# Will this change to a Trainium2 kernel pass its check?

The kernel runs 3 model parts in a row (switch, bloom560, glmedge) on the 8 cores of one Trainium2 chip. It is written with Tile and Bass and kept as a source tree under src/, which a build step joins into one file. The check builds it, runs it in the instruction-level simulator with the race detector on, and compares the outputs with a reference. The source before the change passes.

## The change

~~~diff
--- a/src/bloom560/attention.py
+++ b/src/bloom560/attention.py
@@ -1,16 +1,22 @@
+from src.bloom560.qkv import K, Q, TURNED, V, Projection
 from src.common.arena import BF
 from src.common.kernel import ACTF, ALU
 PHASES = ((0, 0), (1, 0), (0, 1), (1, 1))
 SLOTS = 4
-V = (slice(0, 128), slice(2, 130))
+ALL = (slice(0, 128), slice(2, 130))
 OWN = (slice(0, 64), slice(63, 127))
 SUM = (64, 127)
 class Phase:
-    def __init__(self, k, x, t):
-        self.k, self.x, self.t = k, x, t
+    def __init__(self, k, x, t, projections):
+        self.k, self.x, self.t, self.projections = k, x, t, projections
         self.h, self.c = PHASES[x]
         self.q, self.key = (k.a.qb2, k.a.kb2) if self.h else (k.a.qa2, k.a.ka2)
         self.tiles, self.keys = range(4 * self.c, 4 * self.c + 4), range(4 * self.c + 4)
+    def wait_for(self, *what):
+        for projection in self.projections[: self.c + 1]:
+            for m in what:
+                for counter, tick in projection.ticks[m]:
+                    counter.wait(self.k.nc.tensor, tick)
     def slot(self):
         s = self.t["s1"]
         self.t["s1"] += 1
@@ -20,6 +26,8 @@
         return s, self.k.a.bank(2 * (s % 2), 2)
     def score(self, i):
         k, a, nc = self.k, self.k.a, self.k.nc
+        if i == self.tiles[0]:
+            self.wait_for(Q, K)
         n, (s, out) = 128 * i + 128, self.slot()
         for x in range(0, n, 512):
             last = nc.tensor.matmul(out[:, x : min(n, x + 512)], self.q[:, 128 * i : 128 * i + 128], self.key[:, x : min(n, x + 512)], start=True, stop=True)
@@ -68,13 +76,15 @@
     def mix(self, j):
         k, a, nc, t, c = self.k, self.k.a, self.k.nc, self.t, self.c
         s, first = t[self.x, j], max(j, 4 * c)
-        if j == 0 and self.x >= 2:
-            k.act.wait(nc.tensor, t["sent", self.x - 2])
+        if j == 0:
+            self.wait_for(TURNED)
+            if self.x >= 2:
+                k.act.wait(nc.tensor, t["sent", self.x - 2])
         k.act.wait(nc.tensor, t["exp", s])
         for i in range(first, 4 * c + 4):
             out = a.bank(6 + self.x % 2)[:, 128 * (i - 4 * c) : 128 * (i - 4 * c) + 128]
             p = a.pt2[:, s % SLOTS, 128 * (i - first) : 128 * (i - first) + 128]
-            last = nc.tensor.matmul(out, p, a.v2[:, j, V[self.h]], start=j == 0 and i == first, stop=i == j, skip_group_check=True)
+            last = nc.tensor.matmul(out, p, a.v2[:, j, ALL[self.h]], start=j == 0 and i == first, stop=i == j, skip_group_check=True)
         t["mix", s] = t["mixed", self.x] = k.pe(last)
     def finish(self):
         k, a, nc, v, dve, bank = self.k, self.k.a, self.k.nc, self.k.nc.vector, self.k.dve, 6 + self.x % 2
@@ -88,7 +98,7 @@
         k.pe.wait(nc.scalar, k.pe(last))
         mix = a.mix2[64 * self.h : 64 * self.h + 64, :, 64 * self.c : 64 * self.c + 64].rearrange("p s (b j) -> p b s j", b=2)
         self.t["sent", self.x] = k.act(nc.scalar.copy(mix, turned.rearrange("p (b s j) -> p b s j", b=2, s=8)))
-def beside(one, two):
+def beside(one, two, steps={}, tail=()):
     todo = [] if two is None else list(two.keys)
     behind = None
     for i in range(4):
@@ -100,26 +110,35 @@
             if behind is not None:
                 two.mix(behind)
             behind = j
+        if i in steps:
+            steps[i]()
     if one is not None:
         one.terms()
+    if tail:
+        tail[0]()
     if two is not None:
         two.mix(behind)
     if one is not None:
         one.rows()
+    if tail:
+        tail[1]()
     if two is not None:
         two.finish()
-def attention(k, project):
-    nc, t = k.nc, {"s1": 0, "s2": 0}
-    phases = [Phase(k, x, t) for x in range(4)]
-    def wait(ticks):
-        for counter, tick in ticks.values():
-            counter.wait(nc.tensor, tick)
-    wait(project(0))
-    beside(phases[0], None)
-    beside(phases[1], phases[0])
-    phases[1].slot(), phases[1].slot()
-    wait(project(1))
-    beside(phases[2], phases[1])
+def attention(k, loads):
+    t = {"s1": 0, "s2": 0}
+    one, two = Projection(k, 0, (0, 1, 2, 3)), Projection(k, 1, (3, 1, 6, 6))
+    phases = [Phase(k, x, t, (one, two)) for x in range(4)]
+    one.project(K)
+    one.project(Q)
+    one.project(V)
+    beside(phases[0], None, steps={3: one.turn})
+    def keys():
+        two.project(K, one.ticks[K])
+        k.pe.wait(k.nc.sync, k.pe.n)
+        loads()
+    beside(phases[1], phases[0], tail=(keys, lambda: two.project(Q, one.ticks[TURNED])))
+    free = lambda: [(k.act, t["sent", 0])]
+    beside(phases[2], phases[1], steps={1: lambda: two.project(V, free()), 2: two.turn})
     beside(phases[3], phases[2])
     beside(None, phases[3])
 
--- a/src/bloom560/qkv.py
+++ b/src/bloom560/qkv.py
@@ -1,29 +1,32 @@
 from src.bloom560.config import KIN
 from src.common.arena import BF
 from src.common.kernel import ACTF, ALU, chain
-def project(k, c):
-    nc, a, pe, v, s = k.nc, k.a, k.pe, k.nc.vector, k.nc.scalar
-    z = (a.zall2_1 if c else a.zall2_0)[:].rearrange("p r k (b j) -> p k b r j", b=2)
-    cols, t = slice(512 * c, 512 * c + 512), {}
-    ticks = {}
-    for m in (1, 0, 2):
-        bank = a.bank(m)
-        ticks[m] = pe(chain(nc, bank.rearrange("p (b r j) -> p b r j", b=2, r=8), ((a.wqkv2[:, i, m, :], z[:, i, :, :, :]) for i in range(KIN))))
-        rows_a, rows_b = slice(0, 64), slice(64, 128)
-        pe.wait(s, ticks[m])
-        if m == 2:
-            vt_tick = k.act(s.activation(a.vt2[:, cols], bank, ACTF.Identity, bias=a.bias2[:, 2:3]))
-            continue
-        pe.wait(v, ticks[m])
-        tile_a, tile_b, bias, scale = (a.ka2, a.kb2, a.bias2[:, 1:2], 1.0) if m else (a.qa2, a.qb2, a.bias2[:, 0:1], 0.125)
-        first = a.bias2[rows_a, 1:2] if m else a.bias2[rows_a, 3:4]
-        t["kq"[m == 0] + "a"] = k.act, k.act(s.activation(tile_a[rows_a, cols], bank[rows_a, :], ACTF.Identity, bias=first, scale=scale))
-        t["kq"[m == 0] + "b"] = k.dve, k.dve(v.tensor_scalar(tile_b[rows_b, cols], bank[rows_b, :], bias[rows_b, :], scale, op0=ALU.add, op1=ALU.mult))
-    k.act.wait(nc.tensor, vt_tick)
-    vt = a.bank(3, dtype=BF)[:, 0:512]
-    for i in range(4):
-        last = nc.tensor.transpose(vt[:, 128 * i : 128 * i + 128], a.vt2[:, 512 * c + 128 * i : 512 * c + 128 * i + 128], a.ident[:])
-    pe.wait(s, pe(last))
-    t["v"] = k.act, k.act(s.copy(a.v2[:, 4 * c : 4 * c + 4, :].rearrange("p i (h e) -> p i h e", h=2)[:, :, :, 0:64], vt.rearrange("p (i h e) -> p i h e", i=4, h=2)))
-    return t
+Q, K, V, TURNED = range(4)
+class Projection:
+    def __init__(self, k, c, banks):
+        self.k, self.c, self.banks, self.ticks = k, c, banks, {}
+    def project(self, m, free=()):
+        k, a, c, nc, v, s = self.k, self.k.a, self.c, self.k.nc, self.k.nc.vector, self.k.nc.scalar
+        z = (a.zall2_1 if c else a.zall2_0)[:].rearrange("p r k (b j) -> p k b r j", b=2)
+        for counter, tick in free:
+            counter.wait(nc.tensor, tick)
+        cols, bank, head_a, head_b = slice(512 * c, 512 * c + 512), a.bank(self.banks[m]), slice(0, 64), slice(64, 128)
+        k.pe.wait(s, k.pe(chain(nc, bank.rearrange("p (b r j) -> p b r j", b=2, r=8), ((a.wqkv2[:, i, m, :], z[:, i, :, :, :]) for i in range(KIN)))))
+        if m == V:
+            self.ticks[V] = [(k.act, k.act(s.activation(a.vt2[:, cols], bank, ACTF.Identity, bias=a.bias2[:, 2:3])))]
+            return
+        k.pe.wait(v, k.pe.n)
+        tile_a, tile_b, scale, bias_a = (a.ka2, a.kb2, 1.0, a.bias2[:, 1:2]) if m == K else (a.qa2, a.qb2, 0.125, a.bias2[:, 3:4])
+        one = k.act(s.activation(tile_a[head_a, cols], bank[head_a, :], ACTF.Identity, bias=bias_a[head_a, :], scale=scale))
+        two = k.dve(v.tensor_scalar(tile_b[head_b, cols], bank[head_b, :], a.bias2[head_b, m : m + 1], scale, op0=ALU.add, op1=ALU.mult))
+        self.ticks[m] = [(k.act, one), (k.dve, two)]
+    def turn(self):
+        k, a, c, nc = self.k, self.k.a, self.c, self.k.nc
+        k.act.wait(nc.tensor, self.ticks[V][0][1])
+        vt = a.bank(self.banks[TURNED], dtype=BF)[:, 0:512]
+        for i in range(4):
+            last = nc.tensor.transpose(vt[:, 128 * i : 128 * i + 128], a.vt2[:, 512 * c + 128 * i : 512 * c + 128 * i + 128], a.ident[:])
+        k.pe.wait(nc.scalar, k.pe(last))
+        out = a.v2[:, 4 * c : 4 * c + 4, :].rearrange("p i (h e) -> p i h e", h=2)[:, :, :, 0:64]
+        self.ticks[TURNED] = [(k.act, k.act(nc.scalar.copy(out, vt.rearrange("p (i h e) -> p i h e", i=4, h=2))))]
 
--- a/src/bloom560/sections.py
+++ b/src/bloom560/sections.py
@@ -1,4 +1,4 @@
-from src.bloom560 import attention, front, load, mlp, outproj, prepare, qkv
+from src.bloom560 import attention, front, load, mlp, outproj, prepare
 from src.common.norm import LN_EXP
 from src.common.order import finished, section
 from src.common.warm import warm
@@ -19,7 +19,6 @@
         finished(k, k.dve, "z2t")
         prepare.pad(k)
 def attend(k):
-    nc = k.nc
     with section(
         k, "bloom_attention",
         pe="ps ident wqkv2 zall2_0 zall2_1 vt2 qa2 qb2 ka2 kb2 cc2 future pt2 v2 nat2 zeros",
@@ -28,25 +27,21 @@
         pool="strip3 odd3",
     ):
         glm_front.constants(k)
-        def project(c):
-            ticks = qkv.project(k, c)
-            if c:
-                k.pe.wait(nc.sync, k.pe.n)
-                load.load_up(k, (2, 7))
-                load.load_row_biases(k)
-                load.load_down(k, range(2, 5))
-            return ticks
-        warm(k, 3, 20)
-        attention.attention(k, project)
+        def loads():
+            load.load_up(k, (2, 7))
+            load.load_row_biases(k)
+            load.load_down(k, range(2, 6))
+        warm(k, 3, 16)
+        attention.attention(k, loads)
 def feed(k):
     nc = k.nc
     with section(
         k, "bloom_mlp",
         pe="ps zeros ones brow2 ident y0b got2 wo2 z3 h3t hid2 y1b odd3h " + " ".join(f"wu2_{i} wd2_{i}" for i in range(8)),
         act="ps mv2 shift2 z3 h3t gm2f bm2f hid2 cols y1b r3",
-        dve="ps st2 mv2 shift2 z3 h3t gm2f bm2f y1b junk3 r3 odd3 odd3r odd3h x4own strip3 own3 g3 g3f w3g w3u",
+        dve="ps st2 mv2 shift2 z3 h3t gm2f bm2f y1b junk3 r3 odd3 odd3r odd3h strip3 own3 g3 g3f w3g w3u",
     ):
-        late = load.load_down(k, (5, 6, 7))
+        late = load.load_down(k, (6, 7))
         gain = glm_load.load_gain(k)
         warm(k, 2, 12)
         ticks = outproj.project(k)
@@ -58,7 +53,10 @@
         k.pe.wait(nc.sync, k.pe.n)
         glm_load.load_down(k)
         nc.scalar.preload_act_table_set(LN_EXP)
-        glm_mlp.fold(k, loaded)
+        glm_mlp.fold(k, loaded, "gate", range(8))
+        glm_mlp.fold(k, loaded, "up", range(4))
         done = mlp.down(k, gelu, late)
         glm_front.turn(k, *glm_front.round_rows(k, done))
+        finished(k, k.dve, "x4own")
+        glm_mlp.fold(k, loaded, "up", range(4, 8))
 
--- a/src/common/exchange.py
+++ b/src/common/exchange.py
@@ -8,10 +8,14 @@
             inc = cc.remote_dma_broadcast_einops(out, in_, remote_sem=sem, local_sem=cc.sems[-1], **pattern)
             cc.wait_inc(sem, inc, acquire=[out])
             cc.wait_inc(cc.sems[-1], k.nc.gpsimd.remote_dma_broadcast_local_sem_inc, acquire_for_writing=[in_], block_collective=True)
-def to_rank0(k, tile, every, place, store):
+def on_rank0(k, work):
+    for arm in k.tc.SwitchCoreId([mybir.EngineType.SP], n=128):
+        if arm.logical % 8 == 0:
+            work()
+def to_rank0(k, tile, every, place):
     tc = k.tc
     with tc.collective(replica_groups=CORES, shared_outs=[every], sems=1, stream="outputs") as cc:
-        for arm in tc.SwitchCoreId([mybir.EngineType.Pool, mybir.EngineType.SP], n=128):
+        for arm in tc.SwitchCoreId([mybir.EngineType.Pool], n=128):
             rank = arm.logical % 8
             if rank:
                 peer = get_cc_xor_peer_info(arm.logical, rank, node_id_4=arm.node_id_4)
@@ -21,23 +25,23 @@
             cc.wait_entry_barrier(synchronizes=[])
             masks = [get_cc_xor_peer_info(arm.logical ^ r, r, node_id_4=arm.node_id_4).peer_dma_mask for r in range(1, 8)]
             cc.wait_inc(cc.sems[0], sum(mask.bit_count() for mask in masks), acquire=[every])
-            store()
 def rows_to_rank0(k, tile, every, out):
     sync, n = k.nc.sync, tile.shape[1]
     through_hbm = every is None
-    every = every if every is not None else k.nc.dram_tensor(f"{tile.display_name}_all", [8, 128, n], BF)
+    every = k.nc.dram_tensor(f"{tile.display_name}_all", [8, 128, n], BF) if through_hbm else every
     rows = out[:, :].rearrange("(b r j) f -> b j r f", b=4, r=8)
     def store():
         for b in range(4):
             sync.dma_start(out=rows[b, :, 0, :], in_=tile[32 * b : 32 * b + 32, :])
             part = every[1:, 32 * b : 32 * b + 32, :].rearrange("r j f -> j r f") if through_hbm else every[32 * b : 32 * b + 32, 1:, :]
             sync.dma_start(out=rows[b, :, 1:, :], in_=part)
-    place = (lambda rank: every[rank, :, :]) if through_hbm else (lambda rank: every[:, rank, :])
-    to_rank0(k, tile, every[:, :, :], place, store)
+    to_rank0(k, tile, every[:, :, :], (lambda rank: every[rank, :, :]) if through_hbm else (lambda rank: every[:, rank, :]))
+    return store
 def columns_to_rank0(k, tile, every, out):
     n = tile.shape[1]
     def store():
         k.nc.sync.dma_start(out=out[:, 0:n], in_=tile[:])
         k.nc.sync.dma_start(out=out[:, n:], in_=every[:, 1:, :].rearrange("p r f -> p (r f)"))
-    to_rank0(k, tile, every[:], lambda rank: every[:, rank, :], store)
+    to_rank0(k, tile, every[:], lambda rank: every[:, rank, :])
+    on_rank0(k, store)
 
--- a/src/glmedge/mlp.py
+++ b/src/glmedge/mlp.py
@@ -1,20 +1,21 @@
 from src.common.kernel import ACTF, ALU
 from src.glmedge.config import FT, KT
 BANKS = (0, 1, 2, 7)
-def fold(k, loaded):
+def fold(k, loaded, name, tiles):
     a, v, dve = k.a, k.nc.vector, k.dve
-    for ticket in loaded["g"]:
+    if "g" in loaded:
+        for ticket in loaded.pop("g"):
+            v.wait_ge(*ticket)
+        dve.wait(v, dve(v.tensor_copy(a.g3f[:], a.g3[:])))
+    for ticket in loaded.pop(name, ()):
         v.wait_ge(*ticket)
-    dve.wait(v, dve(v.tensor_copy(a.g3f[:], a.g3[:])))
-    for w, name in ((a.w3g, "gate"), (a.w3u, "up")):
-        for ticket in loaded[name]:
-            v.wait_ge(*ticket)
-        for t in range(KT):
-            last = v.tensor_scalar_mul(w[:, 0, t, :], w[:, 0, t, :], a.g3f[:, 0, t : t + 1])
-        dve.wait(v, dve(last))
-        for t in range(KT):
-            last = v.scalar_tensor_tensor(w[:, 0, t, :], w[:, 1, t, :], a.g3f[:, 1, t : t + 1], w[:, 0, t, :], op0=ALU.mult, op1=ALU.add)
-        dve(last)
+    w = a.w3g if name == "gate" else a.w3u
+    for t in tiles:
+        last = v.tensor_scalar_mul(w[:, 0, t, :], w[:, 0, t, :], a.g3f[:, 0, t : t + 1])
+    dve.wait(v, dve(last))
+    for t in tiles:
+        last = v.scalar_tensor_tensor(w[:, 0, t, :], w[:, 1, t, :], a.g3f[:, 1, t : t + 1], w[:, 0, t, :], op0=ALU.mult, op1=ALU.add)
+    dve(last)
 def gate_up(k):
     nc, a, pe, v, s, dve, act = k.nc, k.a, k.pe, k.nc.vector, k.nc.scalar, k.dve, k.act
     hid = a.hid3[:].rearrange("p m t -> p (m t)")
--- a/src/schedule.py
+++ b/src/schedule.py
@@ -1,5 +1,5 @@
 from src.bloom560 import sections as bloom
-from src.common.exchange import columns_to_rank0, exchange, rows_to_rank0
+from src.common.exchange import columns_to_rank0, exchange, on_rank0, rows_to_rank0
 from src.glmedge import sections as glm
 from src.switch import sections as switch
 HEADS, ROWS = "R p S t -> S p R t", "R (S j) a f -> S (R j) a f"
@@ -16,10 +16,11 @@
         exchange(k, [(out[:], a.z2t[:, c, :, :]) for c, out in enumerate((a.zall2_0, a.zall2_1))], repeat="R p k t -> S p R k t")
         bloom.attend(k)
         exchange(k, [(a.got2[:], a.mix2[:])], rearrange=HEADS)
-        rows_to_rank0(k, a.y0b, None, k.outs[0])
+        store_y0 = rows_to_rank0(k, a.y0b, None, k.outs[0])
         bloom.feed(k)
         exchange(k, [(a.x4[:], a.x4own[:])], repeat="R p k m -> S p R k m")
-        rows_to_rank0(k, a.y1b, a.y1all, k.outs[1])
+        store_y1 = rows_to_rank0(k, a.y1b, a.y1all, k.outs[1])
+        on_rank0(k, lambda: (store_y0(), store_y1()))
         glm.feed(k)
         exchange(k, [(a.parts3[:], a.part3[:])], rearrange="R p S f -> S p R f")
         glm.finish(k)
~~~

## Review

The diff splits the projection in src/bloom560/attention.py and src/bloom560/qkv.py into steps, gives each a bank from a tuple, and drops the two extra phases[1].slot() takings. This look reads the head of attention.py around its first hunks: which banks do slot, score and the later steps use, and on which waits does each reuse of a bank rest?

~~~text
$ cat -n src/bloom560/attention.py | sed -n '1,78p'
1	from src.common.arena import BF
2	from src.common.kernel import ACTF, ALU
3	PHASES = ((0, 0), (1, 0), (0, 1), (1, 1))
4	SLOTS = 4
5	V = (slice(0, 128), slice(2, 130))
6	OWN = (slice(0, 64), slice(63, 127))
7	SUM = (64, 127)
8	class Phase:
9	    def __init__(self, k, x, t):
10	        self.k, self.x, self.t = k, x, t
11	        self.h, self.c = PHASES[x]
12	        self.q, self.key = (k.a.qb2, k.a.kb2) if self.h else (k.a.qa2, k.a.ka2)
13	        self.tiles, self.keys = range(4 * self.c, 4 * self.c + 4), range(4 * self.c + 4)
14	    def slot(self):
15	        s = self.t["s1"]
16	        self.t["s1"] += 1
17	        if ("read", s - 2) in self.t:
18	            counter, tick = self.t["read", s - 2]
19	            counter.wait(self.k.nc.tensor, tick)
20	        return s, self.k.a.bank(2 * (s % 2), 2)
21	    def score(self, i):
22	        k, a, nc = self.k, self.k.a, self.k.nc
23	        n, (s, out) = 128 * i + 128, self.slot()
24	        for x in range(0, n, 512):
25	            last = nc.tensor.matmul(out[:, x : min(n, x + 512)], self.q[:, 128 * i : 128 * i + 128], self.key[:, x : min(n, x + 512)], start=True, stop=True)
26	        k.pe.wait(nc.vector, k.pe(last))
27	        self.t["read", s] = k.dve, k.dve(nc.vector.tensor_tensor_reduce(
28	            out=out[:, 0:n], in0=out[:, 0:n], in1=a.alibi2[:, self.h, 1024 - n : 1024], scale=-1.0, scalar=3.0e38,
29	            op0=ALU.add, op1=ALU.min, accum_out=a.negm2[:, self.h, i : i + 1],
30	        ))
31	    def terms(self):
32	        a, v, h, dve = self.k.a, self.k.nc.vector, self.h, self.k.dve
33	        own = slice(self.tiles[0], self.tiles[-1] + 1)
34	        dve.wait(v, dve.n)
35	        dve.wait(v, dve(v.tensor_tensor(a.negm2[:, h, own], a.negm2[:, h, own], a.slr2[:, h, own], op=ALU.subtract)))
36	        dve.wait(v, dve(v.tensor_copy(a.cc2[:, h, own, 0], a.negm2[:, h, own])))
37	        self.t["terms", self.x] = dve(v.tensor_tensor(a.cc2[:, h, own, 1], a.negm2[:, h, own], a.cc2[:, h, own, 0], op=ALU.subtract))
38	    def rows(self):
39	        k, a, nc = self.k, self.k.a, self.k.nc
40	        k.dve.wait(nc.tensor, self.t["terms", self.x])
41	        s, out = self.slot()
42	        for i in self.tiles:
43	            last = nc.tensor.matmul(out[0:2, 128 * (i % 4) : 128 * (i % 4) + 128], a.cc2[:, self.h, i, :], a.ident[:], start=True, stop=True)
44	        k.pe.wait(nc.scalar, k.pe(last))
45	        at = 0 if self.h else 64
46	        tick = k.act(nc.scalar.copy(self.q[at : at + 2, 512 * self.c : 512 * self.c + 512], out[0:2, 0:512]))
47	        self.t["read", s] = k.act, tick
48	        self.t["rows", self.x] = tick
49	    def weigh(self, j):
50	        k, a, nc, t, c = self.k, self.k.a, self.k.nc, self.t, self.c
51	        s = t["s2"]
52	        t["s2"] += 1
53	        lo = max(128 * j, 512 * c)
54	        n = 512 * c + 512 - lo
55	        if j == 0:
56	            k.act.wait(nc.tensor, t["rows", self.x])
57	        if s >= 2:
58	            k.act.wait(nc.tensor, t["exp", s - 2])
59	        out, diagonal = a.bank(4 + s % 2)[:, 0:n], 128 * j >= 512 * c
60	        last = nc.tensor.matmul(out, self.key[:, 128 * j : 128 * j + 128], self.q[:, lo : lo + n], start=True, stop=not diagonal)
61	        if diagonal:
62	            last = nc.tensor.matmul(out[:, 0:128], a.ident[:], a.future[:], start=False, stop=True)
63	        k.pe.wait(nc.scalar, k.pe(last))
64	        if s >= SLOTS:
65	            k.pe.wait(nc.scalar, t["mix", s - SLOTS])
66	        t["exp", s] = k.act(nc.scalar.activation(a.pt2[:, s % SLOTS, 0:n], out, ACTF.Exp, bias=a.slr2[:, self.h, j : j + 1]))
67	        self.t[self.x, j] = s
68	    def mix(self, j):
69	        k, a, nc, t, c = self.k, self.k.a, self.k.nc, self.t, self.c
70	        s, first = t[self.x, j], max(j, 4 * c)
71	        if j == 0 and self.x >= 2:
72	            k.act.wait(nc.tensor, t["sent", self.x - 2])
73	        k.act.wait(nc.tensor, t["exp", s])
74	        for i in range(first, 4 * c + 4):
75	            out = a.bank(6 + self.x % 2)[:, 128 * (i - 4 * c) : 128 * (i - 4 * c) + 128]
76	            p = a.pt2[:, s % SLOTS, 128 * (i - first) : 128 * (i - first) + 128]
77	            last = nc.tensor.matmul(out, p, a.v2[:, j, V[self.h]], start=j == 0 and i == first, stop=i == j, skip_group_check=True)
78	        t["mix", s] = t["mixed", self.x] = k.pe(last)
~~~

Lines 14-20, 57-59 and 75 of src/bloom560/attention.py answer it: score and rows take banks 2*(s%2) and the next, waiting on the read of s-2; weigh takes 4+s%2 after exp s-2; mix takes 6+x%2. From the hunks at finish and beside: in which old order do those steps run, and when is bank 6 or 7 read by finish and what does finish write there?

~~~text
$ cat -n src/bloom560/attention.py | sed -n '79,126p'
79	    def finish(self):
80	        k, a, nc, v, dve, bank = self.k, self.k.a, self.k.nc, self.k.nc.vector, self.k.dve, 6 + self.x % 2
81	        out = a.bank(bank).rearrange("p (u e) -> p u e", u=4)
82	        k.pe.wait(v, self.t["mixed", self.x])
83	        dve.wait(v, dve(v.reciprocal(a.rec2[:, 0:4], out[:, :, SUM[self.h]])))
84	        dve.wait(nc.tensor, dve(v.tensor_tensor(a.nat2[:], out[:, :, OWN[self.h]], a.rec2[:, 0:4].unsqueeze(2).broadcast_to([128, 4, 64]), op=ALU.mult)))
85	        turned = a.bank(bank, dtype=BF)[0:64, 0:512]
86	        for u in range(4):
87	            last = nc.tensor.transpose(turned[:, 128 * u : 128 * u + 128], a.nat2[:, u, :], a.ident[:])
88	        k.pe.wait(nc.scalar, k.pe(last))
89	        mix = a.mix2[64 * self.h : 64 * self.h + 64, :, 64 * self.c : 64 * self.c + 64].rearrange("p s (b j) -> p b s j", b=2)
90	        self.t["sent", self.x] = k.act(nc.scalar.copy(mix, turned.rearrange("p (b s j) -> p b s j", b=2, s=8)))
91	def beside(one, two):
92	    todo = [] if two is None else list(two.keys)
93	    behind = None
94	    for i in range(4):
95	        if one is not None:
96	            one.score(one.tiles[i])
97	        for _ in range(-(-len(todo) // (4 - i))):
98	            j = todo.pop(0)
99	            two.weigh(j)
100	            if behind is not None:
101	                two.mix(behind)
102	            behind = j
103	    if one is not None:
104	        one.terms()
105	    if two is not None:
106	        two.mix(behind)
107	    if one is not None:
108	        one.rows()
109	    if two is not None:
110	        two.finish()
111	def attention(k, project):
112	    nc, t = k.nc, {"s1": 0, "s2": 0}
113	    phases = [Phase(k, x, t) for x in range(4)]
114	    def wait(ticks):
115	        for counter, tick in ticks.values():
116	            counter.wait(nc.tensor, tick)
117	    wait(project(0))
118	    beside(phases[0], None)
119	    beside(phases[1], phases[0])
120	    phases[1].slot(), phases[1].slot()
121	    wait(project(1))
122	    beside(phases[2], phases[1])
123	    beside(phases[3], phases[2])
124	    beside(None, phases[3])
~~~

Lines 79-124 of attention.py answer it: phases ran after the full waits of lines 117 and 121, and finish reads bank 6+x%2 and writes its transposes there. Hazards so far: V on bank 2 against score's slot 1, banks 1, 3, 6 of the second projection, later loads and stores. Line 20 calls a.bank; the import at line 1 names src/common/arena.py: which bytes does bank(2*(s%2), 2) return?

~~~text
$ cat -n src/common/arena.py | sed -n '1,60p'
1	from concourse import mybir
2	BF, F32, I32 = mybir.dt.bfloat16, mybir.dt.float32, mybir.dt.int32
3	SIZE = {BF: 2, F32: 4, I32: 4}
4	BYTES = 210_944
5	W0 = 0
6	WD2, WU2, WO2, WQ2 = 0, 65_536, 131_072, 147_456
7	A0 = 158_208
8	C0 = 206_848
9	def nbytes(free, dtype):
10	    n = SIZE[dtype]
11	    for x in free:
12	        n *= x
13	    return n
14	class Arena:
15	    def __init__(self, tc, *plans):
16	        nc = tc.nc
17	        nc.alloc_sbuf_tensor("arena", [128, BYTES], mybir.dt.uint8)
18	        base = nc.sbuf_base - BYTES
19	        self.plan = {}
20	        for plan in plans:
21	            for name, (offset, free, dtype) in plan.items():
22	                assert name not in self.plan and offset % 32 == 0 and offset + nbytes(free, dtype) <= BYTES, name
23	                self.plan[name] = (offset, free, dtype)
24	                setattr(self, name, nc.alloc_sbuf_tensor_at(name, [128, *free], dtype, offset=base + offset))
25	        self.ps = nc.alloc_psum_tensor("ps", [128, 4096], F32)
26	    def bank(self, b, n=1, dtype=F32):
27	        view = self.ps[:, 512 * b : 512 * (b + n)]
28	        return view if dtype == F32 else view.bitcast(dtype)
29	def stack(base, *items, end=BYTES):
30	    plan, at = {}, base
31	    for name, free, dtype in items:
32	        plan[name] = (at, free, dtype)
33	        at += -(-nbytes(free, dtype) // 32) * 32
34	    assert at <= end, (items[-1][0], at, end)
35	    return plan
~~~

Lines 26-28 of src/common/arena.py answer it: bank(2, 2) begins at column 1024 of ps, exactly where bank(2) of the V projection lies, so slot 1 shares it, and bank itself adds no wait. From the import of src/common/kernel in attention.py line 2: what do k.act, k.pe and chain do?

~~~text
$ cat -n src/common/kernel.py | sed -n '1,80p'
1	import concourse.bass as bass
2	from concourse import mybir
3	from src.common.order import Counter
4	from src.common.stream import Stream
5	ALU, ACTF, AX = mybir.AluOpType, mybir.ActivationFunctionType, mybir.AxisListType
6	CORES = [list(range(8))]
7	class Kernel:
8	    def __init__(self, tc, ins, outs, arena):
9	        self.tc, self.nc, self.ins, self.outs, self.a = tc, tc.nc, ins, outs, arena
10	        nc = self.nc
11	        self.pe, self.act = Counter(tc, "pe", nc.tensor), Counter(tc, "act", nc.scalar)
12	        self.dve, self.pool = Counter(tc, "dve", nc.vector), Counter(tc, "pool", nc.gpsimd)
13	        self.stream = Stream(tc)
14	        self.pid = nc.vector.partition_id()
15	        self.half = self.pid % 2
16	    def find_index(self):
17	        self.pid_s = self.nc.sync.partition_id()
18	        self.half_s = self.pid_s % 2
19	def src(ap, offset, *dims):
20	    return bass.AP(ap, offset, [list(d) for d in dims])
21	def chain(nc, out, pairs):
22	    pairs = list(pairs)
23	    for i, (lhsT, rhs) in enumerate(pairs):
24	        last = nc.tensor.matmul(out, lhsT, rhs, start=i == 0, stop=i == len(pairs) - 1)
25	    return last
~~~

Lines 3, 11-12 and 21-25 of src/common/kernel.py show chain as bare matmuls and the counters as Counter from src/common/order, whose body was not shown. Does Counter.wait order only up to the given tick, and do section and finished from src/common/order.py, used by the changed sections.py, place any dependency inside the attention section or on x4own?

~~~text
$ cat -n src/common/order.py | sed -n '1,80p'
1	from contextlib import contextmanager
2	class Counter:
3	    def __init__(self, tc, name, engine):
4	        self.sem, self.engine, self.n = tc.alloc_semaphore(name), engine, 0
5	        self.seen = {}
6	    def __call__(self, ins, by=1):
7	        ins.then_inc(self.sem, by)
8	        self.n += by
9	        return self.n
10	    def wait(self, engine, tick):
11	        if tick > self.seen.get(engine, 0):
12	            engine.wait_ge(self.sem, tick)
13	            self.seen[engine] = tick
14	    def reset(self):
15	        self.n, self.seen = 0, {}
16	def finished(k, counter, *names):
17	    k.early.setdefault((counter.sem, counter.n), []).extend(getattr(k.a, x)[:] for x in names)
18	@contextmanager
19	def section(k, name, **uses):
20	    counters = dict(pe=k.pe, act=k.act, dve=k.dve, pool=k.pool)
21	    for c in counters.values():
22	        c.reset()
23	    k.stream.reset()
24	    k.early, done = {}, {}
25	    with k.tc.tile_critical(name=name, done=done):
26	        yield
27	        for which, names in uses.items():
28	            c = counters[which]
29	            assert c.n, (name, which)
30	            done.setdefault((c.sem, c.n), []).extend(getattr(k.a, x)[:] for x in names.split())
31	        for key, tensors in (*k.early.items(), *k.stream.done.items()):
32	            done.setdefault(key, []).extend(tensors)
~~~

Lines 10-17 and 25-32 of src/common/order.py answer it: wait covers the ticks up to the named one and none behind it, finished gives an early tick, and section is one tile_critical with ticks stated at its end. The changed sections.py moves wd2 tile 5 into the attention section: in src/bloom560/sections.py, which warm, loads and lists stand around attend and feed, and does anything stand before the first projection?

~~~text
$ cat -n src/bloom560/sections.py | sed -n '1,66p'
1	from src.bloom560 import attention, front, load, mlp, outproj, prepare, qkv
2	from src.common.norm import LN_EXP
3	from src.common.order import finished, section
4	from src.common.warm import warm
5	from src.glmedge import front as glm_front
6	from src.glmedge import load as glm_load
7	from src.glmedge import mlp as glm_mlp
8	from src.switch import combine
9	def begin(k):
10	    with section(
11	        k, "bloom_norm",
12	        pe="ps comb back_in ident z2 vrows wraw2 ba2 wext2 bx2 zeros",
13	        act="ps y0b mv2 z2t",
14	        dve="ps y0b st2 mv2 z2 cols bias2 qa2 qb2 ka2 kb2 v2",
15	    ):
16	        prepare.biases(k)
17	        warm(k, 6, 6)
18	        front.norm(k, *combine.combine(k))
19	        finished(k, k.dve, "z2t")
20	        prepare.pad(k)
21	def attend(k):
22	    nc = k.nc
23	    with section(
24	        k, "bloom_attention",
25	        pe="ps ident wqkv2 zall2_0 zall2_1 vt2 qa2 qb2 ka2 kb2 cc2 future pt2 v2 nat2 zeros",
26	        act="ps bias2 qa2 ka2 qb2 vt2 v2 slr2 pt2 mix2",
27	        dve="ps bias2 qb2 kb2 alibi2 negm2 slr2 cc2 rec2 nat2",
28	        pool="strip3 odd3",
29	    ):
30	        glm_front.constants(k)
31	        def project(c):
32	            ticks = qkv.project(k, c)
33	            if c:
34	                k.pe.wait(nc.sync, k.pe.n)
35	                load.load_up(k, (2, 7))
36	                load.load_row_biases(k)
37	                load.load_down(k, range(2, 5))
38	            return ticks
39	        warm(k, 3, 20)
40	        attention.attention(k, project)
41	def feed(k):
42	    nc = k.nc
43	    with section(
44	        k, "bloom_mlp",
45	        pe="ps zeros ones brow2 ident y0b got2 wo2 z3 h3t hid2 y1b odd3h " + " ".join(f"wu2_{i} wd2_{i}" for i in range(8)),
46	        act="ps mv2 shift2 z3 h3t gm2f bm2f hid2 cols y1b r3",
47	        dve="ps st2 mv2 shift2 z3 h3t gm2f bm2f y1b junk3 r3 odd3 odd3r odd3h x4own strip3 own3 g3 g3f w3g w3u",
48	    ):
49	        late = load.load_down(k, (5, 6, 7))
50	        gain = glm_load.load_gain(k)
51	        warm(k, 2, 12)
52	        ticks = outproj.project(k)
53	        k.pe.wait(nc.sync, ticks[1])
54	        loaded = glm_load.load_gate_up(k) | {"g": gain}
55	        ready = outproj.norm(k, ticks)
56	        glm_front.own_rows(k)
57	        gelu = mlp.up(k, ready)
58	        k.pe.wait(nc.sync, k.pe.n)
59	        glm_load.load_down(k)
60	        nc.scalar.preload_act_table_set(LN_EXP)
61	        glm_mlp.fold(k, loaded)
62	        done = mlp.down(k, gelu, late)
63	        glm_front.turn(k, *glm_front.round_rows(k, done))
~~~

Lines 30-39 and 49 of src/bloom560/sections.py answer it: loads stood behind the second projection only, and warm and constants stand ahead. Of the second projection, the diff's loads now follow only the keys, while its query and value parts still read wqkv2 and zall2_1. Does src/bloom560/config.py place those tiles in the arena?

~~~text
$ grep -rnE 'stack\(|WD2|WU2|WQ2|WO2|W0|A0|C0|wqkv2|zall2|alibi2|vt2|y1all|x4own|own3|brow2|strip3' src/bloom560/config.py
(nothing)
~~~

The moved loads come from src/bloom560/load.py, named by line 1 of sections.py. This look reads that file: which tiles do load_up, load_row_biases and load_down write, and do they carry a wait of their own?

~~~text
$ cat -n src/bloom560/load.py | sed -n '1,70p'
1	from src.common import columns
2	from src.common.kernel import src
3	def load_qkv(k, zeros):
4	    st, a, ins = k.stream, k.a, k.ins
5	    k.pool.wait(k.nc.sync, zeros)
6	    for i, name in enumerate("qkv"):
7	        w = ins[f"bloom560_w_{name}"]
8	        st.load(a.wraw2, a.wraw2[:, i, :, :], w[0:768, :].rearrange("(p k) c -> p k c", p=128))
9	        st.load(a.wext2, a.wext2[0:42, i, :, :], w[768:1020, :].rearrange("(p k) c -> p k c", p=42))
10	        st.load(a.wext2, a.wext2[42:43, i, 0:4, :], w[1020:1024, :].rearrange("(p k) c -> p k c", p=1))
11	    for ext, name in ((a.gx2, "bloom560_g_a"), (a.bx2, "bloom560_b_a")):
12	        columns.direct(k, ext, name, 6, first=768, rows=42)
13	        st.load(ext, ext[42:43, 0:4], ins[name][1020:1024].rearrange("(p k) -> p k", p=1))
14	def load_vectors(k):
15	    st, a, ins = k.stream, k.a, k.ins
16	    for tile, name in ((a.ga2, "bloom560_g_a"), (a.ba2, "bloom560_b_a")):
17	        columns.direct(k, tile, name, 6)
18	    for tile, name in ((a.gm2, "bloom560_g_m"), (a.bm2, "bloom560_b_m")):
19	        columns.direct(k, tile, name, 8)
20	    st.load(a.slope2, a.slope2[:], src(ins["bloom560_slope"], 0, (0, 128), (1, 2)))
21	def load_out_projection(k):
22	    w = k.ins["bloom560_w_o"][:, :].rearrange("(k p) c -> p k c", p=128)
23	    for i in range(0, 8, 4):
24	        k.stream.load(k.a.wo2, k.a.wo2[:, i : i + 4, :], w[:, i : i + 4, :])
25	def load_up(k, chunks):
26	    w = k.ins["bloom560_w_up"][:, :].rearrange("(p k) f -> p k f", p=128)
27	    for c in chunks:
28	        tile = getattr(k.a, f"wu2_{c}")
29	        k.stream.load(tile, tile[:], w[:, c, :])
30	def load_down(k, chunks):
31	    w = k.ins["bloom560_w_down"][:, :].rearrange("(c k p) f -> c p k f", p=128, k=4)
32	    tiles = {c: getattr(k.a, f"wd2_{c}") for c in chunks}
33	    return {c: k.stream.load(tile, tile[:], w[c, :, :, :]) for c, tile in tiles.items()}
34	def load_row_biases(k):
35	    for i, name in enumerate(("b_o", "b_down")):
36	        k.stream.load(k.a.brow2, k.a.brow2[0:1, i, :], k.ins[f"bloom560_{name}"][:].unsqueeze(0))
~~~

The grep over src/bloom560/config.py showed no placement. src/bloom560/load.py lines 25-36 show wu2_2, wu2_7, brow2 and wd2_2 to wd2_5 as targets, without a wait of their own. The names from the diff and these lines are now followed over src/: where are they placed, and which lines read late and the wu2 and wd2 tiles?

~~~text
$ grep -rnE '"wqkv2"|"zall2_|wu2_|wd2_|"brow2"|"alibi2"|"vt2"|late\b|"wraw2"|"v2"|"mix2"|"x4own"|"y1all"' src
src/bloom560/sections.py:45:        pe="ps zeros ones brow2 ident y0b got2 wo2 z3 h3t hid2 y1b odd3h " + " ".join(f"wu2_{i} wd2_{i}" for i in range(8)),
src/bloom560/sections.py:49:        late = load.load_down(k, (5, 6, 7))
src/bloom560/sections.py:62:        done = mlp.down(k, gelu, late)
src/bloom560/mlp.py:16:                w = getattr(a, f"wu2_{t}")
src/bloom560/mlp.py:23:def down(k, ticks, late):
src/bloom560/mlp.py:30:            if lo == 0 and m % 4 == 0 and m // 4 in late:
src/bloom560/mlp.py:31:                nc.tensor.wait_ge(*late[m // 4])
src/bloom560/mlp.py:32:            w = getattr(a, f"wd2_{m // 4}")
src/bloom560/plan.py:3:    **{f"wd2_{c}": (WD2 + 8192 * c, [4, 1024], BF) for c in range(8)},
src/bloom560/plan.py:4:    **{f"wu2_{c}": (WU2 + 8192 * c, [4096], BF) for c in range(8)},
src/bloom560/plan.py:6:    **stack(WQ2, ("wraw2", [3, 6, 128], BF), ("wqkv2", [6, 3, 128], BF), end=A0),
src/bloom560/plan.py:8:    **stack(W0 + 57_344, ("alibi2", [2, 1024], F32), end=WU2),
src/bloom560/plan.py:12:        ("vt2", [1024], BF), ("v2", [8, 130], BF), ("pt2", [4, 512], BF), ("nat2", [4, 64], BF), end=A0 + 22_016,
src/bloom560/plan.py:14:    **stack(A0 + 22_016, ("zall2_0", [8, 6, 64], BF), ("zall2_1", [8, 6, 64], BF), ("mix2", [8, 128], BF), ("got2", [8, 128], BF)),
src/bloom560/plan.py:16:    **stack(A0 + 38_944, ("y1b", [1024], BF), ("brow2", [2, 1024], BF), end=A0 + 45_088),
src/bloom560/load.py:28:        tile = getattr(k.a, f"wu2_{c}")
src/bloom560/load.py:32:    tiles = {c: getattr(k.a, f"wd2_{c}") for c in chunks}
src/switch/sections.py:19:        early, late = constants.build(k)
src/switch/sections.py:58:        constants.build_rows(k, late)
src/switch/sections.py:68:        ready = [(k.dve, read), (k.act, v1), (k.pool, late)]
src/common/constants.py:37:    late = pool(g.iota(a.counti[:, 0:1], pattern=[[0, 1]], base=0, channel_multiplier=1))
src/common/constants.py:38:    return early, late
src/common/constants.py:39:def build_rows(k, late):
src/common/constants.py:41:    k.pool.wait(v, late)
src/glmedge/plan.py:6:    **stack(WU2 + 24_576, ("y2all", [8, 256], BF), ("y1all", [8, 1024], BF)),
src/glmedge/plan.py:7:    **stack(A0 + 30_208, ("hid3", [6, 128], BF), ("gate3", [768], F32), ("y2b", [256], BF), ("junk3", [512], BF), ("x4own", [8, 16], BF), end=A0 + 38_400),
~~~

src/bloom560/plan.py lines 3-16 put wqkv2 and zall2_1 outside wu2_2, wu2_7 and wd2_2 to wd2_5, and src/bloom560/mlp.py lines 30-31 wait on the load tickets of just the tiles in late. Still open is who else holds the bytes of wd2_5, placed at WD2 + 8192 * 5. From these plan lines: which stack lines across src/ start inside the weight region, and what stands in each?

~~~text
$ grep -rnE 'stack\(.*(W0|WD2|WU2)|\((W0|WD2|WU2)|^ +\("(.*)(BF|F32|I32)\)' src
src/bloom560/plan.py:3:    **{f"wd2_{c}": (WD2 + 8192 * c, [4, 1024], BF) for c in range(8)},
src/bloom560/plan.py:4:    **{f"wu2_{c}": (WU2 + 8192 * c, [4096], BF) for c in range(8)},
src/bloom560/plan.py:7:    **stack(WU2 + 16_384, ("wext2", [3, 6, 128], BF), end=WU2 + 21_504),
src/bloom560/plan.py:8:    **stack(W0 + 57_344, ("alibi2", [2, 1024], F32), end=WU2),
src/bloom560/plan.py:11:        ("y0b", [768], BF), ("z2", [768], BF), ("z2t", [2, 6, 64], BF), ("qa2", [1024], BF), ("ka2", [1024], BF), ("qb2", [1024], BF), ("kb2", [1024], BF),
src/bloom560/plan.py:12:        ("vt2", [1024], BF), ("v2", [8, 130], BF), ("pt2", [4, 512], BF), ("nat2", [4, 64], BF), end=A0 + 22_016,
src/bloom560/plan.py:19:        ("slope2", [2], BF), ("ga2", [6], BF), ("ba2", [6], BF), ("gx2", [6], BF), ("bx2", [6], BF), ("ga2f", [6], F32), ("gx2f", [6], F32),
src/bloom560/plan.py:20:        ("gm2", [8], BF), ("bm2", [8], BF), ("gm2f", [8], F32), ("bm2f", [8], F32), ("slr2", [2, 8], F32), ("negm2", [2, 8], F32),
src/bloom560/plan.py:21:        ("cc2", [2, 8, 2], BF), ("rec2", [8], F32), ("bias2", [4], F32), ("st2", [4, 6], F32), ("mv2", [2], F32), ("shift2", [1], F32), end=A0 + 48_160,
src/switch/plan.py:6:    **stack(E0, ("w_e_gate", [6, 1536], BF), ("w_e_up", [6, 1536], BF), ("w_e_down", [12, 768], BF), end=WU2),
src/switch/plan.py:7:    **stack(N0, ("w_raw", [3, 6, 192], BF), ("w_qkv", [6, 3, 128], BF), ("wo1", [8, 768], BF), end=WU2 + 65_536),
src/switch/plan.py:8:    **stack(WU2 + 28_672, ("xo", [768], BF)),
src/switch/plan.py:9:    **stack(WU2 + 30_720, ("bias_a", [1920], BF), ("bias_b", [1408], BF), end=N0),
src/switch/plan.py:11:    **stack(WU2 + 24_576, ("rb1", [1024], F32)),
src/switch/plan.py:16:        ("sel", [2, 128], BF), ("comb", [2, 128], BF), ("compact", [2, 256], BF), ("expand", [2, 2, 128], BF),
src/switch/plan.py:17:        ("sent_in", [2, 768], BF), ("back_in", [2, 768], BF),
src/switch/plan.py:19:    **stack(WU2 + 21_504, ("junk_v", [768], BF), ("junk_s", [768], BF)),
src/switch/plan.py:22:        ("h1", [768], BF), ("sent", [2, 768], BF), ("hc", [6, SLOTS], BF), ("hid1", [12, 192], BF), ("eo", [2, 768], BF),
src/switch/plan.py:23:        ("back", [2, 768], BF), ("relu1", [2, SLOTS], F32), end=A0 + 22_016,
src/switch/plan.py:27:        ("r1", [8], F32), ("r1h", [8], BF), ("r1l", [8], BF), ("negm1", [12], F32), ("rec1", [4], F32), ("rr", [8], F32), ("rhl", [2], BF), end=A0 + 48_640,
src/switch/plan.py:32:    ("count", [256], F32),
src/switch/plan.py:33:    ("pos16", [2, 16], F32),
src/switch/plan.py:34:    ("row16", [2], F32),
src/switch/plan.py:35:    ("counti", [256], I32),
src/switch/plan.py:36:    ("gown", [8], BF), ("gownf", [8], F32), ("gall", [8, 8], BF), ("mown", [8], BF), ("mall", [8, 8], BF), ("mine", [8], BF), ("mexp", [8, 16], BF),
src/switch/plan.py:37:    ("rank", [8], F32), ("val", [2, 2], F32), ("nrow", [2], F32), ("nrowb", [2], BF), ("cnt", [64], F32), ("selg", [2, 128], BF), ("ncmax", [12], F32), ("flag", [2], I32), end=WU2 + 65_536,
src/common/constants.py:6:    ("vrows", [128], BF),
src/common/constants.py:7:    ("cols", [NT], F32),
src/common/constants.py:8:    ("ga1", [6], BF), ("gm1", [6], BF), ("ga1f", [6], F32), ("gm1f", [6], F32),
src/common/constants.py:9:    ("ident", [128], BF),
src/common/constants.py:10:    ("flip", [128], BF),
src/common/constants.py:11:    ("future", [128], BF),
src/common/constants.py:12:    ("below", [128], BF),
src/common/constants.py:13:    ("blocks", [128], BF),
src/common/constants.py:14:    ("ones", [128], BF),
src/common/constants.py:15:    ("zeros", [512], BF),
src/glmedge/plan.py:4:    **stack(WU2, ("wd3", [6, 2048], BF)),
src/glmedge/plan.py:6:    **stack(WU2 + 24_576, ("y2all", [8, 256], BF), ("y1all", [8, 1024], BF)),
src/glmedge/plan.py:11:        ("own3", [128], BF), ("odd3", [16], BF), ("odd3r", [16], F32), ("odd3h", [2, 16], BF), ("r3", [2], F32), ("g3", [2, 8], BF), ("g3f", [2, 8], F32),
~~~

The listing showed no stack of src/bloom560/plan.py at the bytes of wd2_5; who else starts at an unlisted base stays unshown. The deferred store_y0 still reads y0b after feed: where do y0b, w3g and w3u lie, and which lines load or write them?

~~~text
$ grep -rnE 'stack\((A0|WQ2|WO2|W0|C0|WD2)|"w3g"|"w3u"|"y0b"|"h3t"|"hid2"|a\.y0b|a\.w3g|a\.w3u|E0 *=|E0, *N0|N0 *=' src
src/bloom560/front.py:7:    one = dve(v.bn_stats(out=a.st2[:, 0, :], in_=a.y0b[:, 0:256]))
src/bloom560/front.py:9:    v.bn_stats(out=a.st2[:, 1, :], in_=a.y0b[:, 256:768])
src/bloom560/front.py:15:    dve.wait(nc.tensor, dve(v.tensor_scalar(a.z2[:], a.y0b[:], a.mv2[:, 0:1], a.mv2[:, 1:2], op0=ALU.subtract, op1=ALU.mult)))
src/bloom560/plan.py:5:    **stack(WO2, ("wo2", [8, 1024], BF)),
src/bloom560/plan.py:6:    **stack(WQ2, ("wraw2", [3, 6, 128], BF), ("wqkv2", [6, 3, 128], BF), end=A0),
src/bloom560/plan.py:8:    **stack(W0 + 57_344, ("alibi2", [2, 1024], F32), end=WU2),
src/bloom560/plan.py:11:        ("y0b", [768], BF), ("z2", [768], BF), ("z2t", [2, 6, 64], BF), ("qa2", [1024], BF), ("ka2", [1024], BF), ("qb2", [1024], BF), ("kb2", [1024], BF),
src/bloom560/plan.py:14:    **stack(A0 + 22_016, ("zall2_0", [8, 6, 64], BF), ("zall2_1", [8, 6, 64], BF), ("mix2", [8, 128], BF), ("got2", [8, 128], BF)),
src/bloom560/plan.py:15:    **stack(A0 + 22_016, ("hid2", [32, 128], BF), ("h3t", [8, 128], BF), ("z3", [1024], BF)),
src/bloom560/plan.py:16:    **stack(A0 + 38_944, ("y1b", [1024], BF), ("brow2", [2, 1024], BF), end=A0 + 45_088),
src/bloom560/outproj.py:12:        nc.tensor.matmul(a.ps[:, lo:hi], a.ident[:], a.y0b[:, at : at + hi - lo], start=False, stop=False, skip_group_check=True)
src/switch/plan.py:3:E0 = WD2
src/switch/plan.py:4:N0 = WU2 + 37_376
src/switch/plan.py:10:    **stack(A0, ("x1all", [8, 768], BF), ("h1t", [6, 1024], BF)),
src/switch/plan.py:12:    **stack(A0, ("s1", [2, 1024], F32), ("p1", [2, 1024], BF), ("pt1", [2, 1024], BF), ("nat1", [4, 64], BF)),
src/switch/plan.py:13:    **stack(A0 + 24_576, ("qa1", [1024], BF), ("k1", [1024], BF), ("v1", [8, 2, 65], BF), ("qb1", [512], BF), ("mix1", [8, 128], BF), ("got1", [8, 128], BF)),
src/switch/combine.py:10:    first = k.dve(nc.vector.tensor_copy(a.y0b[:, 0:512], a.ps[:, 0:512]))
src/switch/combine.py:12:    return (k.dve, first), (k.act, k.act(nc.scalar.copy(a.y0b[:, 512:768], a.ps[:, 512:768])))
src/schedule.py:19:        rows_to_rank0(k, a.y0b, None, k.outs[0])
src/glmedge/mlp.py:9:    for w, name in ((a.w3g, "gate"), (a.w3u, "up")):
src/glmedge/mlp.py:23:        for i, w in enumerate((a.w3g, a.w3u)):
src/glmedge/plan.py:3:    **stack(WO2, ("w3g", [2, 8, 768], BF), ("w3u", [2, 8, 768], BF), end=A0 + 22_016),
src/glmedge/plan.py:5:    **stack(A0 + 22_016, ("part3", [8, 256], BF), ("parts3", [8, 256], BF)),
src/glmedge/plan.py:7:    **stack(A0 + 30_208, ("hid3", [6, 128], BF), ("gate3", [768], F32), ("y2b", [256], BF), ("junk3", [512], BF), ("x4own", [8, 16], BF), end=A0 + 38_400),
src/glmedge/plan.py:8:    **stack(A0 + 45_088, ("x4", [8, 8, 16], BF)),
src/glmedge/plan.py:14:    **stack(A0 + 48_160, ("strip3", [240], BF)),
src/glmedge/load.py:6:    for name, tile in (("gate", a.w3g), ("up", a.w3u)):
~~~

src/glmedge/plan.py line 3 starts w3g at WO2: 131072 + 2 * 2 * 8 * 768 * 2 = 180224, the end of w3u, which is A0 + 22016 with A0 = 158208. Lines that load w3u were not shown, and y0b's base stays unread. In src/bloom560/plan.py lines 1-24, does y0b begin inside that span, so that the deferred store_y0 would read bytes then held by w3u?

~~~text
$ cat -n src/bloom560/plan.py | sed -n '1,24p'
1	from src.common.arena import A0, BF, F32, W0, WD2, WO2, WQ2, WU2, stack
2	PLAN = {
3	    **{f"wd2_{c}": (WD2 + 8192 * c, [4, 1024], BF) for c in range(8)},
4	    **{f"wu2_{c}": (WU2 + 8192 * c, [4096], BF) for c in range(8)},
5	    **stack(WO2, ("wo2", [8, 1024], BF)),
6	    **stack(WQ2, ("wraw2", [3, 6, 128], BF), ("wqkv2", [6, 3, 128], BF), end=A0),
7	    **stack(WU2 + 16_384, ("wext2", [3, 6, 128], BF), end=WU2 + 21_504),
8	    **stack(W0 + 57_344, ("alibi2", [2, 1024], F32), end=WU2),
9	    **stack(
10	        A0,
11	        ("y0b", [768], BF), ("z2", [768], BF), ("z2t", [2, 6, 64], BF), ("qa2", [1024], BF), ("ka2", [1024], BF), ("qb2", [1024], BF), ("kb2", [1024], BF),
12	        ("vt2", [1024], BF), ("v2", [8, 130], BF), ("pt2", [4, 512], BF), ("nat2", [4, 64], BF), end=A0 + 22_016,
13	    ),
14	    **stack(A0 + 22_016, ("zall2_0", [8, 6, 64], BF), ("zall2_1", [8, 6, 64], BF), ("mix2", [8, 128], BF), ("got2", [8, 128], BF)),
15	    **stack(A0 + 22_016, ("hid2", [32, 128], BF), ("h3t", [8, 128], BF), ("z3", [1024], BF)),
16	    **stack(A0 + 38_944, ("y1b", [1024], BF), ("brow2", [2, 1024], BF), end=A0 + 45_088),
17	    **stack(
18	        A0 + 47_136,
19	        ("slope2", [2], BF), ("ga2", [6], BF), ("ba2", [6], BF), ("gx2", [6], BF), ("bx2", [6], BF), ("ga2f", [6], F32), ("gx2f", [6], F32),
20	        ("gm2", [8], BF), ("bm2", [8], BF), ("gm2f", [8], F32), ("bm2f", [8], F32), ("slr2", [2, 8], F32), ("negm2", [2, 8], F32),
21	        ("cc2", [2, 8, 2], BF), ("rec2", [8], F32), ("bias2", [4], F32), ("st2", [4, 6], F32), ("mv2", [2], F32), ("shift2", [1], F32), end=A0 + 48_160,
22	    ),
23	}
~~~

Lines 10-11 of src/bloom560/plan.py answer it: y0b begins at A0 = 158208, inside w3u, from 131072 + 24576 = 155648 to 180224, so the deferred store_y0 likely reads lost bytes. Earlier in the run, score slot 1 writes bank 2 with no wait on the V activation. Not read: how the detector reports. Which failure does the check report first?

## Verdict

1. The change splits the projection and starts phase 0 after wait_for(Q, K). Before, attention.py lines 114-118 made the tensor engine wait for every projection tick, V's copy included.
2. Projection one puts V in bank 2; the scalar engine reads all 512 columns into vt2. Score of tile 1 takes slot s = 1: line 20 gives bank 2 * (1 % 2) = 2, and arena.py lines 26-28 place it on the same bytes. Line 17 finds no read of s - 2 = -1. The Q ticks precede V's, and order.py lines 10-13 wait for the ticks up to the named one, not for later ones. one.turn, which waits for V, follows score 3. The matmul overwrites 256 columns unordered against the activation; tile_critical with hand-made counters shows no other guard. This likely fires.
3. Projection two: bank 1 waits for K, bank 3 for TURNED, bank 6 for sent 0; phases 0 and 1 use at most 512 score columns. Closed.
4. Early loads: plan.py lines 3-16 keep wqkv2 and zall2_1 apart from wu2_2, wu2_7, brow2 and wd2_2 to wd2_5. Closed for those sources; other holders of wd2_5 remain open.
5. store_y0 moves behind feed. y0b (158208 to 159744) lies in w3u (155648 to 180224), which feed loads and folds: likely a bad read, later in the run.
6. Not worked through: x4own's early tick and the SP stores; open. Step 2 comes first and weighs most: data race.

Forecast: data race.

## The check

~~~text
tile_stack_switch_bloom560_glmedge.py: 38 modules, 1521 lines
E   concourse.bass_interp.WorkerRaceCondition: Worker process crashed during simulation: 1 (exit code 1), 2 (exit code 1), 3 (exit code 1), 4 (exit code 1), 5 (exit code 1), 6 (exit code 1), 7 (exit code 1), 8 (exit code 1)
E   Worker 1 raised bass_rust.PsumBankConflict: PSUM bank conflict (core 0): Activation READ(ps) and the earlier PE WRITE(ps) both use PSUM bank 2, partitions 0-31, and nothing orders them: the earlier instruction is PE instruction #723 and engine Activation is only synchronized with PE instructions through #721. Two engines may not access one 2048-byte PSUM bank within the same 32-partition quadrant at the same time, reads included and whether or not their bytes overlap (here partitions 0-127 on PE and 0-127 on Activation): the bank is one single-ported RAM per partition and the hardware does not arbitrate. On trn2 the NEFF runs to completion and NRT reports TRAINIUM_NC_ERROR_TYPE_PSUM_COLLISION (NRT_EXEC_COMPLETED_WITH_ERR, code 1004), a colliding read can return corrupted data and a colliding Activation or DVE write is mostly dropped; measured for every pairing of a PE write, an Activation read or write and a DVE read or write in one block, clean across quadrants and across banks. Order the two with a semaphore wait, or put them on different banks. (neuron-cc's scheduler fences su
E   Prior Instruction I-1813 :  PE Matmult out=[dt.float32@ps_set+1024:[[4096, 128], [1, 256]]] in=[dt.bfloat16@timed_kernel/ka2_195_set:[[1024, 128], [1, 256]], dt.bfloat16@timed_kernel/qa2_194_set+128:[[1024, 128], [1, 128]]] start_tensor_calc=True stop_tensor_calc=True tile_size=(128, 128) tile_position=(0, 0)  update:S[pe]++1 layer=timed_kernel
E   Current Instruction I-1807 : ACT Activation wait:S[pe]>=94 out=[dt.bfloat16@timed_kernel/vt2_198_set:[[1024, 128], [1, 512]]] in=[dt.float32@ps_set+1024:[[4096, 128], [1, 512]], dt.float32@timed_kernel/bias2_226_set+2:[[4, 128], [1, 1]], 1, 0] func=ActivationFunctionType.Identity  update:S[act]++1 layer=timed_kernel
E   Prior WRITE AP: PhysicalAccessPattern(ap=[[4096, 128], [1, 256]], offset=1024, dtype=dt.float32, dynamic_ap_info=None, memref='ps', memsetref='ps_set', shape_register=None, bass_ap=None)
E   Current READ AP: PhysicalAccessPattern(ap=[[4096, 128], [1, 512]], offset=1024, dtype=dt.float32, dynamic_ap_info=None, memref='ps', memsetref='ps_set', shape_register=None, bass_ap=None)
E   Prior Instruction Traceback:
E     File "test_sim_stack_switch_bloom560_glmedge.py", line 1161, in test_tile_stack_switch_bloom560_glmedge
E       _rtest()
E     File "test_sim_stack_switch_bloom560_glmedge.py", line 867, in test_tile_stack_switch_bloom560_glmedge
E       _ret = tile_stack_switch_bloom560_glmedge_kernel(tc, ins, outs)
E     File "src/main.py:29, in tile_stack_switch_bloom560_glmedge_kernel
E       schedule__run(k)
E     File "src/schedule.py:17, in schedule__run
E       bloom560_sections__attend(k)
E     File "src/bloom560/sections.py:35, in bloom560_sections__attend
E       bloom560_attention__attention(k, loads)
E     File "src/bloom560/attention.py:134, in bloom560_attention__attention
E       bloom560_attention__beside(phases[0], None, steps={3: one.turn})
E     File "src/bloom560/attention.py:106, in bloom560_attention__beside
E       one.score(one.tiles[i])
E     File "src/bloom560/attention.py:33, in score
E       last = nc.tensor.matmul(out[:, x : min(n, x + 512)], self.q[:, 128 * i : 128 * i + 128], self.key[:, x : min(n, x + 512)], start=True, stop=True)
E   Current Instruction Traceback:
E     File "test_sim_stack_switch_bloom560_glmedge.py", line 1161, in test_tile_stack_switch_bloom560_glmedge
E       _rtest()
E     File "test_sim_stack_switch_bloom560_glmedge.py", line 867, in test_tile_stack_switch_bloom560_glmedge
E       _ret = tile_stack_switch_bloom560_glmedge_kernel(tc, ins, outs)
E     File "src/main.py:29, in tile_stack_switch_bloom560_glmedge_kernel
E       schedule__run(k)
E     File "src/schedule.py:17, in schedule__run
E       bloom560_sections__attend(k)
E     File "src/bloom560/sections.py:35, in bloom560_sections__attend
E       bloom560_attention__attention(k, loads)
E     File "src/bloom560/attention.py:133, in bloom560_attention__attention
E       one.project(bloom560_qkv__V)
E     File "src/bloom560/qkv.py:16, in project
E       self.ticks[bloom560_qkv__V] = [(k.act, k.act(s.activation(a.vt2[:, cols], bank, common_kernel__ACTF.Identity, bias=a.bias2[:, 2:3])))]
E   (The other workers' errors are in this exception's `raised`, and on stderr.)
1 failed
~~~

## Finding the cause

The output shows the race detector's PsumBankConflict on bank 2: score at src/bloom560/attention.py:33 against the V activation at qkv.py:16. The verdict text left bank sharing between engines at bank grain within one 32-partition quadrant unstated; the message makes it the rule. Another bank for V needs a check of the users: which lines in src/ take banks, and where do warm and two stand?

~~~text
$ grep -rnE '\.bank\(|Projection\(|a\.ps\[|def warm|y0b|store_y|on_rank0' src
src/bloom560/sections.py:13:        act="ps y0b mv2 z2t",
src/bloom560/sections.py:14:        dve="ps y0b st2 mv2 z2 cols bias2 qa2 qb2 ka2 kb2 v2",
src/bloom560/sections.py:40:        pe="ps zeros ones brow2 ident y0b got2 wo2 z3 h3t hid2 y1b odd3h " + " ".join(f"wu2_{i} wd2_{i}" for i in range(8)),
src/bloom560/mlp.py:9:        bank = a.bank(3 + g % 4)
src/bloom560/mlp.py:33:            last = nc.tensor.matmul(a.ps[:, lo:hi], a.hid2[:, m, :], w[:, m % 4, lo:hi], start=False, stop=m == FT - 1, skip_group_check=True)
src/bloom560/front.py:7:    one = dve(v.bn_stats(out=a.st2[:, 0, :], in_=a.y0b[:, 0:256]))
src/bloom560/front.py:9:    v.bn_stats(out=a.st2[:, 1, :], in_=a.y0b[:, 256:768])
src/bloom560/front.py:15:    dve.wait(nc.tensor, dve(v.tensor_scalar(a.z2[:], a.y0b[:], a.mv2[:, 0:1], a.mv2[:, 1:2], op0=ALU.subtract, op1=ALU.mult)))
src/bloom560/front.py:17:        zt = a.bank(2 + i, dtype=BF)[:, 0:384]
src/bloom560/plan.py:11:        ("y0b", [768], BF), ("z2", [768], BF), ("z2t", [2, 6, 64], BF), ("qa2", [1024], BF), ("ka2", [1024], BF), ("qb2", [1024], BF), ("kb2", [1024], BF),
src/bloom560/outproj.py:6:    return k.nc.tensor.matmul(k.a.ps[:, lo : lo + 512], k.a.ones[0:1, :], k.a.brow2[0:1, i, lo : lo + 512], start=start, stop=False, skip_group_check=True)
src/bloom560/outproj.py:12:        nc.tensor.matmul(a.ps[:, lo:hi], a.ident[:], a.y0b[:, at : at + hi - lo], start=False, stop=False, skip_group_check=True)
src/bloom560/outproj.py:16:            last = nc.tensor.matmul(a.ps[:, lo:hi], a.got2[:, r, :], a.wo2[:, r, lo:hi], start=False, stop=r == 7, skip_group_check=True)
src/bloom560/outproj.py:23:        last = v.bn_stats(out=a.st2[:, i, :], in_=a.ps[:, lo:hi])
src/bloom560/outproj.py:30:    first = dve(v.tensor_scalar(a.z3[:, 0:512], a.ps[:, 0:512], a.mv2[:, 0:1], a.mv2[:, 1:2], op0=ALU.subtract, op1=ALU.mult))
src/bloom560/outproj.py:32:    second = act(s.activation(a.z3[:, 512:1024], a.ps[:, 512:1024], ACTF.Identity, bias=a.shift2[:], scale=a.mv2[:, 1:2]))
src/bloom560/outproj.py:37:        zt = a.bank(bank, dtype=BF)
src/bloom560/attention.py:26:        return s, self.k.a.bank(2 * (s % 2), 2)
src/bloom560/attention.py:67:        out, diagonal = a.bank(4 + s % 2)[:, 0:n], 128 * j >= 512 * c
src/bloom560/attention.py:85:            out = a.bank(6 + self.x % 2)[:, 128 * (i - 4 * c) : 128 * (i - 4 * c) + 128]
src/bloom560/attention.py:91:        out = a.bank(bank).rearrange("p (u e) -> p u e", u=4)
src/bloom560/attention.py:95:        turned = a.bank(bank, dtype=BF)[0:64, 0:512]
src/bloom560/attention.py:129:    one, two = Projection(k, 0, (0, 1, 2, 3)), Projection(k, 1, (3, 1, 6, 6))
src/bloom560/prepare.py:50:    pe.wait(v, pe(columns.turn(k, a.bank(7))))
src/bloom560/prepare.py:51:    cols = dve(v.tensor_copy(a.cols[:], a.bank(7).bitcast(BF)[:, 0 : columns.NT]))
src/bloom560/prepare.py:54:        out = a.bank(7)[:, m : m + 1]
src/bloom560/prepare.py:62:    dve.wait(v, dve(v.tensor_tensor(a.bias2[:, 0:3], a.bank(7)[:, 0:3], a.cols[:, at : at + 3], op=ALU.add)))
src/bloom560/qkv.py:13:        cols, bank, head_a, head_b = slice(512 * c, 512 * c + 512), a.bank(self.banks[m]), slice(0, 64), slice(64, 128)
src/bloom560/qkv.py:26:        vt = a.bank(self.banks[TURNED], dtype=BF)[:, 0:512]
src/switch/experts.py:8:        outs = {t: a.bank(bank)[:, 256 * (t % 2) : 256 * (t % 2) + SLOTS] for t in tiles}
src/switch/experts.py:25:        out, cols = a.bank((5, 6, 4, 7)[m % 4]), slice(128 * m, 128 * m + 128)
src/switch/experts.py:42:        first, second = a.bank(low)[:, 0 : hi - lo], a.bank(high)[:, 0 : hi - lo]
src/switch/experts.py:61:            out = a.bank(banks[h])[:, (hi - lo) * h * (lo > 0) : (hi - lo) * (h * (lo > 0) + 1)]
src/switch/experts.py:69:            k.act(nc.scalar.copy(a.back[:, :, lo:hi], a.bank(3).rearrange("p (h f) -> p h f", h=2)))
src/switch/route.py:18:    nc, a, ps = k.nc, k.a, k.a.bank(6)
src/switch/route.py:25:    a, v, dve, ps = k.a, k.nc.vector, k.dve, k.a.bank(6)
src/switch/route.py:36:    k.pe.wait(v, k.pe(nc.tensor.matmul(a.bank(6)[:, 17:18], a.blocks[:], a.nrowb[:, 0:1], start=True, stop=True)))
src/switch/route.py:37:    return k.dve(v.tensor_copy(a.nrow[:, 1:2], a.bank(6)[:, 17:18]))
src/switch/route.py:58:    bank = a.bank(7, dtype=BF)
src/switch/front.py:15:    turned = a.bank(4 + i % 4, dtype=BF)[:, 0:D]
(87 lines in all)
~~~

The listing answers it: bank 6 is taken in attention by mix and finish of even phases (lines 85, 91, 95) and by two's V and TURNED (line 129); warm's body lay beyond the lines shown. From the deferred store_y0 in the diff's schedule.py hunk: in src/schedule.py, what order do the y0 rows, feed and the stores take now?

~~~text
$ cat -n src/schedule.py | sed -n '1,34p'
1	from src.bloom560 import sections as bloom
2	from src.common.exchange import columns_to_rank0, exchange, on_rank0, rows_to_rank0
3	from src.glmedge import sections as glm
4	from src.switch import sections as switch
5	HEADS, ROWS = "R p S t -> S p R t", "R (S j) a f -> S (R j) a f"
6	def run(k):
7	    a = k.a
8	    with k.tc.manual_schedule():
9	        switch.attend(k)
10	        exchange(k, [(a.got1[:], a.mix1[:])], rearrange=HEADS)
11	        switch.dispatch(k)
12	        exchange(k, [(a.sent_in[:], a.sent[:])], rearrange=ROWS, sizes=dict(j=16))
13	        switch.expert(k)
14	        exchange(k, [(a.back_in[:], a.back[:])], rearrange=ROWS, sizes=dict(j=16))
15	        bloom.begin(k)
16	        exchange(k, [(out[:], a.z2t[:, c, :, :]) for c, out in enumerate((a.zall2_0, a.zall2_1))], repeat="R p k t -> S p R k t")
17	        bloom.attend(k)
18	        exchange(k, [(a.got2[:], a.mix2[:])], rearrange=HEADS)
19	        store_y0 = rows_to_rank0(k, a.y0b, None, k.outs[0])
20	        bloom.feed(k)
21	        exchange(k, [(a.x4[:], a.x4own[:])], repeat="R p k m -> S p R k m")
22	        store_y1 = rows_to_rank0(k, a.y1b, a.y1all, k.outs[1])
23	        on_rank0(k, lambda: (store_y0(), store_y1()))
24	        glm.feed(k)
25	        exchange(k, [(a.parts3[:], a.part3[:])], rearrange="R p S f -> S p R f")
26	        glm.finish(k)
27	        columns_to_rank0(k, a.y2b, a.y2all, k.outs[2])
~~~

src/glmedge/load.py line 6 appeared earlier as the place that names w3g and w3u as load targets, and sections.py calls load_gate_up inside feed. This look reads that file: over which bytes do these loads write, and does anything in them wait for a read of y0b by a store?

~~~text
$ cat -n src/glmedge/load.py | sed -n '1,30p'
1	def load_gain(k):
2	    st, a, g = k.stream, k.a, k.ins["glmedge_g_m"]
3	    return [st.load(a.g3, a.g3[:, h, :], g[1024 * h : 1024 * h + 1024].rearrange("(p k) -> p k", p=128)) for h in range(2)]
4	def load_gate_up(k):
5	    st, a, got = k.stream, k.a, {}
6	    for name, tile in (("gate", a.w3g), ("up", a.w3u)):
7	        w = k.ins[f"glmedge_w_{name}"][:, :].rearrange("(h p k) f -> h p k f", h=2, p=128)
8	        got[name] = [st.load(tile, tile[:, h, :, :], w[h, :, :, :]) for h in range(2)]
9	    return got
10	def load_down(k):
11	    w = k.ins["glmedge_w_down"][:, :].rearrange("(k p) f -> p k f", p=128)
12	    for i in range(0, 6, 2):
13	        k.stream.load(k.a.wd3, k.a.wd3[:, i : i + 2, :], w[:, i : i + 2, :])
~~~

src/glmedge/load.py lines 6-8 load both halves of w3u and name no wait on y0b, and schedule.py lines 19-23 run store_y0 behind feed, so the step 5 hazard stands apart from the message. This patch treats the message's own cause. With V on bank 6, waited on by turn, what does the check report next?

The message names bank 2: the activation of V (qkv.py:16) reads all 512 columns, and the matmul of score tile 1 (attention.py:33) writes 256 of them with no order between the two engines. Projection one at attention.py:129 gives V bank 2, and slot at line 26 gives slot 1 bank 2 * (1 % 2) = 2. wait_for(Q, K) covers earlier activation ticks, not that of V; the wait for V stands in turn, behind score tile 3. The old wait(project(0)) covered everything. Bank 6 should cure it: in this section mix writes it for phase 0 behind turn's wait for V on the tensor engine, and two projects V there after sent 0. K, Q and score keep their early start.

~~~diff
--- a/src/bloom560/attention.py
+++ b/src/bloom560/attention.py
@@ -126,7 +126,7 @@
         two.finish()
 def attention(k, loads):
     t = {"s1": 0, "s2": 0}
-    one, two = Projection(k, 0, (0, 1, 2, 3)), Projection(k, 1, (3, 1, 6, 6))
+    one, two = Projection(k, 0, (0, 1, 6, 3)), Projection(k, 1, (3, 1, 6, 6))
     phases = [Phase(k, x, t, (one, two)) for x in range(4)]
     one.project(K)
     one.project(Q)
~~~

The conflict on bank 2 likely goes, and the attention section likely runs through. The check likely still fails later: store_y0 reads y0b at bytes 158208 to 159744 after feed has loaded w3u over them, likely a read that reports w3u as the potentially conflicting tensor.

~~~text
tile_stack_switch_bloom560_glmedge.py: 38 modules, 1521 lines
E   concourse.bass_interp.WorkerFailure: Worker process crashed during simulation: 1 (exit code 1)
E   Worker 1 raised RuntimeError: Attempt to read data for sbuf tensor timed_kernel/y0b_191 (id: 104) accessed memory that's potentially conflicting with
E     - timed_kernel/w3u_231 (debug: Some(OpDebugInfo(OpDebugInfoData { op_name: None, tensorizer_id: None, filename: Some("tile_stack_switch_bloom560_glmedge.py"), lineno: Some(27), bass_funcname: Some("common_arena__Arena.__init__"), kernel_name: Some("test_tile_stack_switch_bloom560_glmedge:timed_kernel"), 
E    [len(self.mem_ids) = 163]
E   caused by RuntimeError: in instruction I-3090: OpDebugInfo(OpDebugInfoData { op_name: None, tensorizer_id: None, filename: Some("tile_stack_switch_bloom560_glmedge.py"), lineno: Some(155), bass_funcname: Some("common_exchange__rows_to_rank0.<locals>.store"), kernel_name: Some("test_tile_stack_switch_bloom560_glmedge:timed_kernel"), 
1 failed
~~~

The bank conflict is gone, and the check now refuses the read of y0b in rows_to_rank0's store, with w3u named as the conflicting tensor. A split of the own rows from the received rows looks possible. In src/common/exchange.py, how do on_rank0, to_rank0 and store stand now, and can the read of tile be issued on its own?

~~~text
$ cat -n src/common/exchange.py | sed -n '1,50p'
1	from concourse import mybir
2	from concourse.replica_groups import get_cc_xor_peer_info
3	from src.common.arena import BF
4	from src.common.kernel import CORES
5	def exchange(k, parts, **pattern):
6	    with k.tc.collective(replica_groups=CORES, shared_outs=[out for out, _ in parts], sems=len(parts) + 1) as cc:
7	        for (out, in_), sem in zip(parts, cc.sems):
8	            inc = cc.remote_dma_broadcast_einops(out, in_, remote_sem=sem, local_sem=cc.sems[-1], **pattern)
9	            cc.wait_inc(sem, inc, acquire=[out])
10	            cc.wait_inc(cc.sems[-1], k.nc.gpsimd.remote_dma_broadcast_local_sem_inc, acquire_for_writing=[in_], block_collective=True)
11	def on_rank0(k, work):
12	    for arm in k.tc.SwitchCoreId([mybir.EngineType.SP], n=128):
13	        if arm.logical % 8 == 0:
14	            work()
15	def to_rank0(k, tile, every, place):
16	    tc = k.tc
17	    with tc.collective(replica_groups=CORES, shared_outs=[every], sems=1, stream="outputs") as cc:
18	        for arm in tc.SwitchCoreId([mybir.EngineType.Pool], n=128):
19	            rank = arm.logical % 8
20	            if rank:
21	                peer = get_cc_xor_peer_info(arm.logical, rank, node_id_4=arm.node_id_4)
22	                route = dict(pid=peer.peer_pid, routing_id=peer.peer_routing_id, dma_engine_mask=peer.peer_dma_mask)
23	                cc.remote_dma(place(rank), tile[:], remote_sem=cc.sems[0], **route)
24	                continue
25	            cc.wait_entry_barrier(synchronizes=[])
26	            masks = [get_cc_xor_peer_info(arm.logical ^ r, r, node_id_4=arm.node_id_4).peer_dma_mask for r in range(1, 8)]
27	            cc.wait_inc(cc.sems[0], sum(mask.bit_count() for mask in masks), acquire=[every])
28	def rows_to_rank0(k, tile, every, out):
29	    sync, n = k.nc.sync, tile.shape[1]
30	    through_hbm = every is None
31	    every = k.nc.dram_tensor(f"{tile.display_name}_all", [8, 128, n], BF) if through_hbm else every
32	    rows = out[:, :].rearrange("(b r j) f -> b j r f", b=4, r=8)
33	    def store():
34	        for b in range(4):
35	            sync.dma_start(out=rows[b, :, 0, :], in_=tile[32 * b : 32 * b + 32, :])
36	            part = every[1:, 32 * b : 32 * b + 32, :].rearrange("r j f -> j r f") if through_hbm else every[32 * b : 32 * b + 32, 1:, :]
37	            sync.dma_start(out=rows[b, :, 1:, :], in_=part)
38	    to_rank0(k, tile, every[:, :, :], (lambda rank: every[rank, :, :]) if through_hbm else (lambda rank: every[:, rank, :]))
39	    return store
40	def columns_to_rank0(k, tile, every, out):
41	    n = tile.shape[1]
42	    def store():
43	        k.nc.sync.dma_start(out=out[:, 0:n], in_=tile[:])
44	        k.nc.sync.dma_start(out=out[:, n:], in_=every[:, 1:, :].rearrange("p r f -> p (r f)"))
45	    to_rank0(k, tile, every[:], lambda rank: every[:, rank, :])
46	    on_rank0(k, store)
~~~

Lines 33-39 of src/common/exchange.py answer it: tile is read in store's line 35 and every in lines 36-37, so the own rows need no arrival. The own rows would pass through a switch block of their own on SP, ahead of the collective. Where in lib/concourse/tile.py do wait_inc, collective and SwitchCoreId stand?

~~~text
$ grep -rnE 'def (wait_inc|SwitchCoreId|collective|wait_entry_barrier|remote_dma|manual_schedule)\b' lib/concourse/tile.py
(library or docs, not printed)
~~~

The grep pointed to lib/concourse/tile.py lines 727 (wait_inc), 2266 (collective) and 2623 (SwitchCoreId). The docstring at 727 lists further instructions that wait for arrivals. Would own-row stores placed ahead of the collective wait for the arrivals of the seven other cores?

~~~text
$ cat -n lib/concourse/tile.py | sed -n '727,800p'
(library or docs, not printed)
~~~

The same grep pointed to lib/concourse/tile.py line 2623 for SwitchCoreId. This look reads there: may a switch block on SP occur twice?

~~~text
$ cat -n lib/concourse/tile.py | sed -n '2623,2690p'
(library or docs, not printed)
~~~

The docstring at lib/concourse/tile.py 727 ties the wait for arrivals to accesses of the acquired buffer and some listed cases, among them a crossbar transpose scheduled behind the marker and this core's writes into an SBUF write block shared with an acquired buffer; own rows name no acquired buffer. The docstring of SwitchCoreId at 2623 speaks of several switches with the same n and bars one from standing inside another. Does an early store of the own rows free y0b before feed overwrites it?

The message names y0b, read by store in rows_to_rank0 after its bytes were last written through w3u. y0b begins at A0 = 158208 (bloom560/plan.py:10-11) and ends at 158208 + 768 * 2 = 159744; w3g and w3u (glmedge/plan.py:3) reach from 131072 to 180224, w3u from 155648. feed calls load_gate_up (glmedge/load.py:6-8), which loads w3u. The change made rows_to_rank0 return store, and schedule.py:23 calls it behind feed; before, to_rank0 ran it ahead of feed. The read at exchange.py:35 needs no arrival, so it can run on rank 0 ahead of the collective, while y0b still holds its rows. The received rows, the part that must wait for the other cores, stay deferred behind feed.

~~~diff
--- a/src/common/exchange.py
+++ b/src/common/exchange.py
@@ -30,11 +30,14 @@
     through_hbm = every is None
     every = k.nc.dram_tensor(f"{tile.display_name}_all", [8, 128, n], BF) if through_hbm else every
     rows = out[:, :].rearrange("(b r j) f -> b j r f", b=4, r=8)
+    def own():
+        for b in range(4):
+            sync.dma_start(out=rows[b, :, 0, :], in_=tile[32 * b : 32 * b + 32, :])
     def store():
         for b in range(4):
-            sync.dma_start(out=rows[b, :, 0, :], in_=tile[32 * b : 32 * b + 32, :])
             part = every[1:, 32 * b : 32 * b + 32, :].rearrange("r j f -> j r f") if through_hbm else every[32 * b : 32 * b + 32, 1:, :]
             sync.dma_start(out=rows[b, :, 1:, :], in_=part)
+    on_rank0(k, own)
     to_rank0(k, tile, every[:, :, :], (lambda rank: every[rank, :, :]) if through_hbm else (lambda rank: every[:, rank, :]))
     return store
 def columns_to_rank0(k, tile, every, out):
~~~

The read of y0b likely finds its own bytes, since it is traced ahead of feed and the loads of w3u. The deferred stores read the HBM copy and y1all. The check likely passes; what remains uncertain is the end of the run, which no output has shown yet.

~~~text
tile_stack_switch_bloom560_glmedge.py: 38 modules, 1524 lines
Relative error of output 0 in the simulator: 4.050e-03
Relative error of output 1 in the simulator: 6.750e-03
Relative error of output 2 in the simulator: 8.001e-03
1 passed
~~~

The fix was run again with one part left out at a time (lines of the changed kernel):
- src/bloom560/attention.py:129: needed; without it: E   concourse.bass_interp.WorkerRaceCondition: Worker process crashed during simulation: 1 (exit code 1), 2 (exit code 1), 3 (exit code 1), 4 (exit code 1), 5 (exit code 1), 6 (exit code 1), 7 (exit c
- src/common/exchange.py:33: needed; without it: E   NameError: name 'own' is not defined
- src/common/exchange.py:35: needed; without it: E   concourse.bass_interp.WorkerFailure: Worker process crashed during simulation: 1 (exit code 1)
- src/common/exchange.py:38: needed; without it: E   AssertionError: relative error 3.533294e-01 > 2e-2 in output 0

## Why

Projection one puts V in bank 2, which score tile 1 takes as slot 1. wait_for(Q, K) covers activation ticks before V's, and turn's wait for V follows score tile 3. The first run ended in PsumBankConflict between that matmul and V's activation; V on bank 6 removed it. The next run stopped at store's read of y0b, whose bytes lie in w3u, loaded by feed; schedule.py runs store_y0 behind feed. With the own rows stored ahead of feed the check passed; with the late read at exchange.py:35 left in store, WorkerFailure returned.

In the source before and the version that passed, the tensor engine waited for V's activation before the next matmul into V's bank, and y0b's own rows were stored ahead of feed; the first version run lacked both, the second only the latter.

Read before the verdict: src/bloom560/attention.py:1-78, src/bloom560/attention.py:79-126, src/common/arena.py:1-60, src/common/kernel.py:1-80, src/common/order.py:1-80, src/bloom560/sections.py:1-66, src/bloom560/load.py:1-70, src/bloom560/plan.py:1-24.
